# Will this change to a Trainium2 kernel pass its check?

The kernel runs 3 model parts in a row (wan, longf, mobilellm) on the 8 cores of one Trainium2 chip. It is written with Tile and Bass and kept as a source tree under src/, which a build step joins into one file. The check builds it, runs it in the instruction-level simulator with the race detector on, and compares the outputs with a reference. The source before the change passes.

## The change

~~~diff
--- a/src/common/consts.py
+++ b/src/common/consts.py
@@ -20,7 +20,7 @@
         table[even + 1, 1, even] = -1.0
         table[even, 1, even + 1] = 1.0
         self.stage = arena["tables"]
-        fetch(ctx, nc.scalar, "tables", [(self.stage[:], nc.inline_tensor(table, name="pair_tables")[:, :, :])], [self.stage])
+        fetch(ctx, nc.sync, "tables", [(self.stage[:], nc.inline_tensor(table, name="pair_tables")[:, :, :])], [self.stage])
         self.ident, self.turn, self.ones = arena["ident"], arena["turn"], arena["ones"]
         nc.gpsimd.memset(self.ones[:], 1.0)
         self.nc, self.values, self.known = nc, arena["values"], {}
--- a/src/common/order.py
+++ b/src/common/order.py
@@ -5,19 +5,22 @@
 def chain(*stages):
     for s in stages:
         yield from s
-def weave(main, other, lag=0, rate=1.0):
-    owed, step = 0.0, 0
-    for _ in main:
-        step += 1
-        if step > lag:
-            owed += rate
-        while owed >= 1.0 and next(other, other) is not other:
-            owed -= 1.0
+def first(n, stage):
+    for _ in range(n):
+        next(stage, None)
         yield
-    yield from other
-def once(work, *args):
-    work(*args)
-    yield
+def along(main, *lanes):
+    owed = [0.0] * len(lanes)
+    for step, _ in enumerate(main):
+        for n, (stage, first, rate) in enumerate(lanes):
+            if step >= first:
+                owed[n] += rate
+            while owed[n] >= 1.0:
+                owed[n] -= 1.0
+                next(stage, None)
+        yield
+    for stage, _, _ in lanes:
+        yield from stage
 def pipeline(n, *steps):
     for i in range(n + max(skew for skew, _ in steps)):
         for skew, work in steps:
--- a/src/common/stream.py
+++ b/src/common/stream.py
@@ -1,7 +1,7 @@
 from src.common.arena import Buf
 from src.common.types import BF16
 SLOT = 4608
-SLOTS = 10
+SLOTS = 9
 def ring_buf(stages):
     return Buf("ring", (128, SLOT), BF16, stages[0], stages[-1], copies=SLOTS)
 class Load:
--- a/src/mobilellm/layer.py
+++ b/src/mobilellm/layer.py
@@ -20,7 +20,7 @@
     ctx.net.land(ctx.net.post("y2", table, [hold], [y]), ctx.nc.sync)
 def store_rows(ctx):
     store(ctx, ctx.outs[2].rearrange("(g p) d -> p g d", p=128), ctx.arena["m_hold"][:])
-def run(ctx, h):
+def run(ctx, h, stores):
     sent = qkv.project(ctx, h, RING)
     kv_tiles = [ctx.arena["m_kv"], *(t.dsts[0] for t in sent[3:]), sent[2]]
     for t in ctx.net.forward(sent):
@@ -32,5 +32,6 @@
     for name in ("m_kv_near", "m_kv_far", "m_kv_hop"):
         ctx.net.retire(name, ctx.nc.sync)
     x1 = sublayer.attention_out(ctx, mix)
+    stores()
     output(ctx, sublayer.feed_forward(ctx, sublayer.norm(ctx, x1), x1))
 
--- a/src/schedule.py
+++ b/src/schedule.py
@@ -34,17 +34,17 @@
         drain(wan_output.rows(ctx))
         y0 = wan_output.send(ctx, holds[0])
         longf.run(ctx, handed[0])
-        ctx.net.land(y0, nc.sync)
-        ctx.net.retire("y0", nc.sync)
         longf_output.rows(ctx)
         h = mobilellm_handover.columns(ctx)
         mobilellm_handover.rows(ctx)
         y1 = longf_output.send(ctx, holds[1])
-        mobilellm.run(ctx, h)
-        ctx.net.land(y1, nc.sync)
-    store(ctx, outs[0][:, :], holds[0][:, :])
-    store(ctx, outs[1][:, :], holds[1][:, :])
-    mobilellm.store_rows(ctx)
+        def stores():
+            ctx.stream.ahead(99)
+            for i, t in enumerate((y0, y1)):
+                ctx.net.land(t, nc.sync)
+                store(ctx, outs[i][:, :], holds[i][:, :])
+        mobilellm.run(ctx, h, stores)
+        mobilellm.store_rows(ctx)
     for name in list(ctx.net.open):
         ctx.net.retire(name, nc.sync)
 
--- a/src/wan/attention.py
+++ b/src/wan/attention.py
@@ -5,26 +5,29 @@
 from src.common.vectors import wide
 from src.wan.config import HEADS, T
 S, TR, AV = (4, 6), (3,), (2,)
-def attend(ctx, t, keys, values, mix):
+def attend(ctx, keys, values, mix):
     nc, a, vec = ctx.nc, ctx.arena, ctx.vecs["wan"]
     q, rq, ps, p, pT, st, out = a["qT"], a["rq"], {}, {}, {}, {}, {}
-    def scores(i):
-        ps[i] = ctx.banks.take(S, (128, 1024), F32)
+    def scores(u):
+        t, i = divmod(u, HEADS)
+        ps[u] = ctx.banks.take(S, (128, 1024), F32)
         for b, k in enumerate(keys):
-            nc.tensor.matmul(ps[i][:, T * b:T * b + T], q[:, i, 128 * t:128 * t + 128], k[:, i, :], start=True, stop=True)
-    def weights(i):
-        p[i], st[i] = a.next("p"), a.next("st")
-        exponents(ctx, ps[i][:], p[i][:], st[i], rq[:, t:t + 1])
-    def turn(i):
-        divide(ctx, p[i][:], st[i])
-        pT[i] = a.next("pT")
-        flip(ctx, TR, p[i][:], [(128 * b, 128) for b in range(8)], pT[i][:], nc.vector.tensor_copy if i % 3 == 2 else nc.scalar.copy)
-    def sums(i):
+            nc.tensor.matmul(ps[u][:, T * b:T * b + T], q[:, i, 128 * t:128 * t + 128], k[:, i, :], start=True, stop=True)
+    def weights(u):
+        t = u // HEADS
+        p[u], st[u] = a.next("p"), a.next("st")
+        exponents(ctx, ps[u][:], p[u][:], st[u], rq[:, t:t + 1])
+    def turn(u):
+        divide(ctx, p[u][:], st[u])
+        pT[u] = a.next("pT")
+        flip(ctx, TR, p[u][:], [(128 * b, 128) for b in range(8)], pT[u][:], nc.vector.tensor_copy if u % 3 == 2 else nc.scalar.copy)
+    def sums(u):
+        t, i = divmod(u, HEADS)
         g, j = divmod(i, 4)
         if j == 0:
             out[g] = ctx.banks.take(AV, (128, 4, 128), F32)
-        accumulate(nc, out[g][:, j, :], [(v[:, 128 * i:128 * i + 128], pT[i][:, b, :]) for b, v in enumerate(values)])
+        accumulate(nc, out[g][:, j, :], [(v[:, 128 * i:128 * i + 128], pT[u][:, b, :]) for b, v in enumerate(values)])
         if i in (3, 5):
-            nc.vector.tensor_add(mix[:, 4 * g:4 * g + j + 1, :], out[g][:, 0:j + 1, :], wide(vec.col("b_v", 4 * g, j + 1), 128))
-    yield from pipeline(HEADS, (0, scores), (1, weights), (2, turn), (3, sums))
+            nc.vector.tensor_add(mix[t][:, 4 * g:4 * g + j + 1, :], out[g][:, 0:j + 1, :], wide(vec.col("b_v", 4 * g, j + 1), 128))
+    yield from pipeline(2 * HEADS, (0, scores), (1, weights), (2, turn), (3, sums))
 
--- a/src/wan/cross.py
+++ b/src/wan/cross.py
@@ -18,12 +18,12 @@
             w = ctx.stream.get(f"w_cq.{i // 3}", shape=(12, 384))
             at = 128 * (i % 3)
             accumulate(nc, ps[:, j, :], [(w[:, k, at:at + 128], xb[:, k, :]) for k in range(KT)])
-            if j % 2:
+            if j == 1 and g == 0:
                 yield
         rows = slice(4 * g, 4 * g + n)
         nc.vector.tensor_add(cq[:, rows, :], ps[:], wide(vec.col("b_cq", 4 * g, n), 128))
         nc.scalar.activation(sq[:, rows, :], cq[:, rows, :], ACT.Square)
-    yield
+        yield
     ctx.sums[t] = row_sums(ctx, ACC, f"cq{t}", sq, stat, stat_in, [slice(0, 128)])
     yield
 def attend(ctx, t, cq, stat, stat_in, rc, mix):
--- a/src/wan/layer.py
+++ b/src/wan/layer.py
@@ -1,16 +1,14 @@
-from src.common.order import chain, drain, weave
+from src.common.order import along, chain, drain, first
 from src.wan import attention, cross, ffn, ln1, mod, output, proj, reduce, start
 from src.wan.config import HEADS, T
 from src.wan.proj import TURN
 def begin(ctx, fetch_more):
     a = ctx.arena
+    start.inputs(ctx)
     ctx.stream.ahead(3)
-    start.inputs(ctx)
-    ctx.stream.ahead(2)
     start.vectors(ctx)
-    ctx.stream.ahead(4)
+    ctx.stream.ahead(6)
     start.memory_rows(ctx)
-    ctx.stream.ahead(1)
     fetch_more()
     ctx.consts.cast()
     mod.condition(ctx)
@@ -62,19 +60,22 @@
     ctx.q_sums = proj.row_sums(ctx, TURN, "q", sq, a["qstat"], a["qstat_in"], [slice(0, 128), slice(128, 256)])
     ctx.arrivals += ctx.net.forward(ctx.v_sent)
     yield
-def source(ctx):
+def source_keys(ctx):
     a, vec = ctx.arena, ctx.vecs["wan"]
     yield from start.memory(ctx)
     sq, pairs = a.next("sq"), []
     yield from proj.heads(ctx, "w_ck", lambda k: a["memT"][:, k, :], lambda i: a["gg"][:, i:i + 1], lambda i: a["bg"][:, 12 + i:13 + i],
                           lambda i: vec.col("b_ck", i), sq, lambda j, xg: pairs.append(xg))
     t = proj.post_key_sums(ctx, "mstat", sq, "mstat", "mstat_in")
-    yield from proj.values(ctx, "w_cv", lambda t, k: a["memT"][:, k, 128 * t:128 * t + 128], a["cv"])
+    yield
     rk = a.next("rk")
     proj.key_scale(ctx, "mstat", t, "mstat", "mstat_in", rk)
     for j in range(3):
         cross.source_keys(ctx, pairs[j], rk, j)
     yield
+def source_values(ctx):
+    a = ctx.arena
+    yield from proj.values(ctx, "w_cv", lambda t, k: a["memT"][:, k, 128 * t:128 * t + 128], a["cv"])
 def before_attention(ctx, res):
     proj.query_scale(ctx, "q", ctx.q_sums, ctx.arena["qstat"], ctx.arena["qstat_in"], ctx.arena["rq"])
     yield
@@ -88,29 +89,27 @@
     k = keys(ctx)
     for _ in range(HEADS + 2):
         next(k)
-    drain(weave(values(ctx), k, lag=0), queries(ctx))
-    drain(weave(source(ctx), chain(before_attention(ctx, res), prepare), lag=2))
+    drain(along(values(ctx), (k, 0, 1)), queries(ctx))
+    ck, cv = source_keys(ctx), source_values(ctx)
+    drain(along(ck, (before_attention(ctx, res), 2, 1), (prepare, 3, 1)))
     for t in ctx.arrivals:
         net.land(t, nc.tensor)
     k_tiles = [a["k_own"], *ctx.k_in]
     v_rows = [v[:, t, :] for v in (a["v_own"], *ctx.v_in) for t in range(2)]
     mix, xb, cq, stat, stat_in, rc = ([a.next(n) for _ in range(2)] for n in ("mixT", "xb", "cqT", "cstat", "cstat_in", "rc"))
-    drain(attention.attend(ctx, 0, k_tiles, v_rows, mix[0]))
-    drain(weave(attention.attend(ctx, 1, k_tiles, v_rows, mix[1]),
-                chain(reduce.attention_out(ctx, 0, "w_o", mix[0], res[0], xb[0], 2, "in_o"),
-                      cross.queries(ctx, 0, xb[0], cq[0], stat[0], stat_in[0]), reduce.add_bias(ctx, res[0], 2)), rate=1.7))
+    out = [reduce.attention_out(ctx, t, "w_o", mix[t], res[t], xb[t], 2, "in_o") for t in range(2)]
+    query = [cross.queries(ctx, t, xb[t], cq[t], stat[t], stat_in[t]) for t in range(2)]
+    drain(along(attention.attend(ctx, k_tiles, v_rows, mix), (first(2, cv), 2, 0.5), (out[0], 9, 1), (cv, 12, 1)))
     for name in ("k_near", "k_far", "k_hop", "v_near", "v_far", "v_hop"):
-        net.retire(name, nc.vector)
-    mix[0] = a.next("mixT")
-    drain(weave(cross.attend(ctx, 0, cq[0], stat[0], stat_in[0], rc[0], mix[0]),
-                reduce.attention_out(ctx, 1, "w_o", mix[1], res[1], xb[1], 2, "in_o")))
-    xb2 = [a.next("xb") for _ in range(2)]
-    drain(weave(reduce.attention_out(ctx, 0, "w_co", mix[0], res[0], xb2[0], None, "in_co"),
-                chain(cross.queries(ctx, 1, xb[1], cq[1], stat[1], stat_in[1]), reduce.add_bias(ctx, res[1], 2)), lag=2))
-    mix[1] = a.next("mixT")
-    drain(weave(cross.attend(ctx, 1, cq[1], stat[1], stat_in[1], rc[1], mix[1]), ffn.norm(ctx, 0, res[0], xb2[0])))
-    drain(weave(reduce.attention_out(ctx, 1, "w_co", mix[1], res[1], xb2[1], None, "in_co"), ffn.up(ctx, range(0, 9), 0), lag=2, rate=1.5))
-    drain(weave(ffn.norm(ctx, 1, res[1], xb2[1]), reduce.add_bias(ctx, res[0], 1)), ffn.up(ctx, range(0, 9), 1),
+        net.retire(name, nc.sync)
+    mix2, xb2 = [a.next("mixT") for _ in range(2)], [a.next("xb") for _ in range(2)]
+    seek = [cross.attend(ctx, t, cq[t], stat[t], stat_in[t], rc[t], mix2[t]) for t in range(2)]
+    out2 = [reduce.attention_out(ctx, t, "w_co", mix2[t], res[t], xb2[t], None, "in_co") for t in range(2)]
+    drain(query[0], along(seek[0], (chain(reduce.add_bias(ctx, res[0], 2), out[1]), 0, 1)))
+    drain(along(out2[0], (chain(query[1], reduce.add_bias(ctx, res[1], 2)), 2, 1)))
+    drain(along(seek[1], (ffn.norm(ctx, 0, res[0], xb2[0]), 0, 1)))
+    drain(along(out2[1], (ffn.up(ctx, range(0, 9), 0), 2, 1.5)))
+    drain(along(ffn.norm(ctx, 1, res[1], xb2[1]), (reduce.add_bias(ctx, res[0], 1), 0, 1)), ffn.up(ctx, range(0, 9), 1),
           reduce.add_bias(ctx, res[1], 1), ffn.up(ctx, range(9, 18)))
     drain(ffn.down(ctx, res, half_done))
 
--- a/src/wan/ln1.py
+++ b/src/wan/ln1.py
@@ -9,7 +9,7 @@
     x, n, mv, nT = a["x_rows"], a["n_rows"], a["mv"], a["nT"]
     row_stats(ctx, mv[:, t, :], a["bn"][:, t], x[:, t, :], EPS)
     nc.vector.tensor_scalar(n[:, t, :], x[:, t, :], mv[:, t, 0:1], mv[:, t, 1:2], op0=ALU.subtract, op1=ALU.mult)
-    rows_to_cols(ctx, RING, n[:, t], KT, lambda k0, m, ps: nc.scalar.copy(nT[:, t, k0:k0 + m, :], ps[:, :, :]), 6)
+    rows_to_cols(ctx, RING, n[:, t], KT, lambda k0, m, ps: nc.vector.tensor_copy(nT[:, t, k0:k0 + m, :], ps[:, :, :]), 6)
 def residual(ctx, t, res):
     nc = ctx.nc
     rows_to_cols(ctx, RING, ctx.arena["x_rows"][:, t], KT, lambda k0, m, ps: nc.scalar.copy(res[:, k0:k0 + m, :], ps[:, :, :]), 6)
--- a/src/wan/plan.py
+++ b/src/wan/plan.py
@@ -15,7 +15,7 @@
         Buf("x_rows", (128, 2, 1536), BF16, s, "w_mod"), Buf("n_rows", (128, 2, 1536), BF16, s, "w_mod"),
         Buf("bn", (128, 2, 3, 6), F32, s, s), Buf("mv", (128, 2, 2), F32, s, s),
         Buf("nT", (128, 2, KT, 128), BF16, s, "w_mod"),
-        Buf("mem_rows", (128, 2, 1536), BF16, s, "w_mem"), Buf("memT", (128, KT, MEM), BF16, "w_kv", "w_mem"),
+        Buf("mem_rows", (128, 2, 1536), BF16, s, "w_mem"), Buf("memT", (128, KT, MEM), BF16, "w_mem", "w_att"),
         Buf("xres", (128, KT, 128), F32, s, "w_down", copies=2),
         Buf("hT", (128, 2, KT, 128), BF16, "w_mod", "w_q"),
         Buf("cs_rows", (128, 2, 2, 64), BF16, s, "w_mod"), Buf("cs_twice", (128, 2, 2, 128), BF16, s, "w_mod"),
@@ -48,7 +48,7 @@
         Buf("h2T", (128, 2, KT, 128), BF16, "w_ln2", "w_up"),
         Buf("hid", (128, UP_TILES, T), BF16, "w_up", "w_down"),
         Buf("x3T", (128, KT, T), BF16, "w_down", "w_out"), Buf("x3b", (128, 8, 6, 32), BF16, "w_down", "l_qkv"),
-        Buf("y_rows", (128, 2, 1536), BF16, "w_out", "l_out"),
+        Buf("y_rows", (128, 2, 1536), BF16, "w_out", "m_out"),
     ]
 def loads(ins):
     out = []
--- a/src/wan/proj.py
+++ b/src/wan/proj.py
@@ -25,7 +25,7 @@
     nc, a = ctx.nc, ctx.arena
     cos, sin = (a[n][:].unsqueeze(1).broadcast_to([128, 2, T]) for n in ("cosT", "sinT"))
     t1, t2 = a.next("t1"), a.next("t1")
-    nc.gpsimd.tensor_mul(t1[:], xg[:], cos)
+    nc.vector.tensor_mul(t1[:], xg[:], cos)
     ps = ctx.banks.take(TURN, (128, 2, T), F32)
     for j in range(2):
         nc.tensor.matmul(ps[:, j, :], ctx.consts.turn[:], xg[:, j, :], start=True, stop=True)
--- a/src/wan/start.py
+++ b/src/wan/start.py
@@ -5,15 +5,15 @@
 RING = (4, 5, 6, 7)
 def inputs(ctx):
     nc, a, ins = ctx.nc, ctx.arena, ctx.ins
-    fetch(ctx, nc.scalar, "cond", [(a["cond_rows"][:], ins["wan_cond"].rearrange("o (t p) -> (o t) p", p=128))], [a["cond_rows"]])
+    fetch(ctx, nc.sync, "cond", [(a["cond_rows"][:], ins["wan_cond"].rearrange("o (t p) -> (o t) p", p=128))], [a["cond_rows"]])
     x = a["x_rows"]
     fetch(ctx, nc.scalar, "x", [(x[:, t, :], ins["wan_x"][128 * t:128 * t + 128, :]) for t in range(2)], [x])
     ctx.vecs["b_mod"] = Vectors(ctx, "b_", [("b_mod", ins["wan_b_mod"])], nc.scalar)
 def vectors(ctx):
     names = ["b_q", "b_k", "b_ck", "g_qn", "g_kn", "g_ckn", "g_cqn", "b_cq", "b_v", "b_cv", "b_o", "b_co", "b_down", "b_up"]
-    ctx.vecs["wan"] = Vectors(ctx, "w_", [(n, ctx.ins["wan_" + n]) for n in names], ctx.nc.sync)
+    ctx.vecs["wan"] = Vectors(ctx, "w_", [(n, ctx.ins["wan_" + n]) for n in names], ctx.nc.scalar)
     a = ctx.arena
-    fetch(ctx, ctx.nc.sync, "cs", [(a["cs_rows"][:, i], ctx.ins[n].rearrange("(t p) e -> p t e", p=128)) for i, n in enumerate(("wan_cos", "wan_sin"))], [a["cs_rows"]])
+    fetch(ctx, ctx.nc.scalar, "cs", [(a["cs_rows"][:, i], ctx.ins[n].rearrange("(t p) e -> p t e", p=128)) for i, n in enumerate(("wan_cos", "wan_sin"))], [a["cs_rows"]])
 def products(ctx):
     nc, a, v = ctx.nc, ctx.arena, ctx.vecs["wan"]
     v.turn(RING)
~~~

## Review

The change moves loads between queues, shortens the ring to 9 slots, moves the lands of y0 and y1, and reorders the wan stages. The first question is how src/schedule.py orders posts, lands, retires and stores, and which arena and stream it builds.

~~~text
$ cat -n src/schedule.py | sed -n '1,60p'
1	from src.common import consts
2	from src.common.arena import Arena, Banks
3	from src.common.context import Ctx
4	from src.common.exchange import Net
5	from src.common.order import chain, drain
6	from src.common.rank0 import store
7	from src.common.stream import Stream, ring_buf
8	from src.common.types import BF16
9	from src.longf import handover as longf_handover
10	from src.longf import layer as longf
11	from src.longf import output as longf_output
12	from src.longf import plan as longf_plan
13	from src.longf import start as longf_start
14	from src.mobilellm import handover as mobilellm_handover
15	from src.mobilellm import layer as mobilellm
16	from src.mobilellm import plan as mobilellm_plan
17	from src.mobilellm import start as mobilellm_start
18	from src.wan import layer as wan
19	from src.wan import output as wan_output
20	from src.wan import plan as wan_plan
21	def run(tc, ins, outs, sbuf, psum):
22	    nc = tc.nc
23	    stages = wan_plan.STAGES + longf_plan.STAGES + mobilellm_plan.STAGES
24	    arena = Arena(sbuf, [ring_buf(stages), *consts.bufs(stages), *wan_plan.bufs(), *longf_plan.bufs(stages[0]), *mobilellm_plan.bufs(stages[0])], stages)
25	    ctx = Ctx(nc, tc, ins, outs, arena, Banks(psum))
26	    ctx.net, ctx.rank = Net(tc), nc.partition_id()
27	    ctx.stream = Stream(tc, arena, wan_plan.loads(ins) + longf_plan.loads(ins) + mobilellm_plan.loads(ins))
28	    holds = [nc.dram_tensor(f"y{i}_hold", shape, BF16) for i, shape in enumerate(([1024, 1536], [640, 768]))]
29	    with tc.manual_schedule():
30	        ctx.consts = consts.Consts(ctx)
31	        handed = []
32	        wan.run(ctx, lambda: (longf_start.fetches(ctx), mobilellm_start.fetches(ctx)),
33	                chain(longf.prepare(ctx), mobilellm.prepare(ctx)), lambda: handed.append(longf_handover.send(ctx)))
34	        drain(wan_output.rows(ctx))
35	        y0 = wan_output.send(ctx, holds[0])
36	        longf.run(ctx, handed[0])
37	        ctx.net.land(y0, nc.sync)
38	        ctx.net.retire("y0", nc.sync)
39	        longf_output.rows(ctx)
40	        h = mobilellm_handover.columns(ctx)
41	        mobilellm_handover.rows(ctx)
42	        y1 = longf_output.send(ctx, holds[1])
43	        mobilellm.run(ctx, h)
44	        ctx.net.land(y1, nc.sync)
45	    store(ctx, outs[0][:, :], holds[0][:, :])
46	    store(ctx, outs[1][:, :], holds[1][:, :])
47	    mobilellm.store_rows(ctx)
48	    for name in list(ctx.net.open):
49	        ctx.net.retire(name, nc.sync)
~~~

The printed lines show the old order: y0 landed and retired on nc.sync at lines 37 and 38, and the stores stood after the manual_schedule block at lines 45 to 47. The change drops that retire and moves the stores inside. This look asks how src/common/arena.py places buffers by stage and how Banks and copies are rotated, because memT, y_rows and the ring change their lifetime or size.

~~~text
$ cat -n src/common/arena.py | sed -n '1,80p'
1	from dataclasses import dataclass
2	from concourse import bass, mybir
3	BANK = 2048
4	LIMIT = 212_800
5	@dataclass(frozen=True)
6	class Buf:
7	    name: str
8	    shape: tuple
9	    dtype: object
10	    first: str
11	    last: str
12	    copies: int = 1
13	    @property
14	    def slot_bytes(self):
15	        n = 1
16	        for d in self.shape[1:]:
17	            n *= d
18	        return -(-n * mybir.dt.size(self.dtype) // 32) * 32
19	    @property
20	    def bytes(self):
21	        return self.slot_bytes * self.copies
22	def place(bufs, stages):
23	    at = {s: i for i, s in enumerate(stages)}
24	    span = {b.name: (at[b.first], at[b.last]) for b in bufs}
25	    placed = {}
26	    for b in sorted(bufs, key=lambda b: -b.bytes * (1 + span[b.name][1] - span[b.name][0])):
27	        lo, hi = span[b.name]
28	        assert lo <= hi, b.name
29	        taken = sorted((placed[o.name], placed[o.name] + o.bytes) for o in bufs
30	                       if o.name in placed and span[o.name][0] <= hi and lo <= span[o.name][1])
31	        off = 0
32	        for a, z in taken:
33	            if off + b.bytes <= a:
34	                break
35	            off = max(off, z)
36	        assert off + b.bytes <= LIMIT, f"SBUF plan: no room for {b.name}"
37	        placed[b.name] = off
38	    return placed
39	class Arena:
40	    def __init__(self, pool, bufs, stages):
41	        self.pool, self.bufs = pool, {b.name: b for b in bufs}
42	        assert len(self.bufs) == len(bufs), "two buffers of one name"
43	        self.offsets, self.made, self.turn = place(bufs, stages), {}, {}
44	    def __getitem__(self, name):
45	        if name not in self.made:
46	            self.made[name] = self.next(name)
47	        return self.made[name]
48	    def next(self, name):
49	        b = self.bufs[name]
50	        turn = self.turn[name] = self.turn.get(name, -1) + 1
51	        off = self.offsets[name] + b.slot_bytes * (turn % b.copies)
52	        return self.pool.tile(list(b.shape), b.dtype, name=f"{name}_{turn}", offset=off)
53	class Banks:
54	    def __init__(self, pool):
55	        self.pool, self.turn, self.count = pool, {}, 0
56	    def take(self, ring, shape, dtype):
57	        turn = self.turn[ring] = self.turn.get(ring, -1) + 1
58	        self.count += 1
59	        bank = ring[turn % len(ring)]
60	        return self.pool.tile(list(shape), dtype, name=f"ps{self.count}", offset=bank * BANK)
~~~

The arena lines answer the question on placement: first fit by size times span, copies by modulo. The next question is which order src/wan/layer.py issues its stages in before the change, and where tiles are taken.

~~~text
$ cat -n src/wan/layer.py | sed -n '1,80p'
1	from src.common.order import chain, drain, weave
2	from src.wan import attention, cross, ffn, ln1, mod, output, proj, reduce, start
3	from src.wan.config import HEADS, T
4	from src.wan.proj import TURN
5	def begin(ctx, fetch_more):
6	    a = ctx.arena
7	    ctx.stream.ahead(3)
8	    start.inputs(ctx)
9	    ctx.stream.ahead(2)
10	    start.vectors(ctx)
11	    ctx.stream.ahead(4)
12	    start.memory_rows(ctx)
13	    ctx.stream.ahead(1)
14	    fetch_more()
15	    ctx.consts.cast()
16	    mod.condition(ctx)
17	    ln1.normalize(ctx, 0)
18	    ln1.normalize(ctx, 1)
19	    start.products(ctx)
20	    mod.own_part(ctx)
21	    t = mod.post(ctx)
22	    start.rotary(ctx)
23	    res = [a.next("xres") for _ in range(2)]
24	    for i in range(2):
25	        ln1.residual(ctx, i, res[i])
26	    mod.land(ctx, t)
27	    ln1.modulate(ctx)
28	    return res
29	def keys(ctx):
30	    a, nc, vec = ctx.arena, ctx.nc, ctx.vecs["wan"]
31	    sq, sums = a.next("sq"), []
32	    def done(j, xg):
33	        t3 = a.next("t3")
34	        proj.rope(ctx, xg, lambda t1, t2: nc.vector.tensor_add(t3[:], t1[:], t2[:]))
35	        sums.append(t3)
36	    yield from proj.heads(ctx, "w_k", lambda k: a["hT"][:, :, k, :], lambda i: vec.col("g_kn", i), lambda i: a["bg"][:, 6 + i:7 + i],
37	                          lambda i: vec.col("b_k", i), sq, done)
38	    t = proj.post_key_sums(ctx, "kstat", sq, "kstat", "kstat_in")
39	    yield
40	    rk = a.next("rk")
41	    proj.key_scale(ctx, "kstat", t, "kstat", "kstat_in", rk)
42	    wide = rk[:].unsqueeze(1).broadcast_to([128, 2, T])
43	    for j in range(3):
44	        nc.vector.tensor_mul(a["k_own"][:, 2 * j:2 * j + 2, :], sums[j][:], wide)
45	    ctx.k_sent = ctx.net.gather("k", *ctx.k_in, a["k_own"])
46	    yield
47	def values(ctx):
48	    a = ctx.arena
49	    yield from proj.values(ctx, "w_v", lambda t, k: a["hT"][:, t, k, :], a["v_own"])
50	    ctx.v_sent = ctx.net.gather("v", *ctx.v_in, a["v_own"])
51	    yield
52	def queries(ctx):
53	    a, nc, vec = ctx.arena, ctx.nc, ctx.vecs["wan"]
54	    sq = a.next("sq")
55	    def done(j, xg):
56	        proj.rope(ctx, xg, lambda t1, t2: nc.vector.tensor_add(a["qT"][:, 2 * j:2 * j + 2, :], t1[:], t2[:]))
57	    for unit, _ in enumerate(proj.heads(ctx, "w_q", lambda k: a["hT"][:, :, k, :], lambda i: vec.col("g_qn", i),
58	                                        lambda i: a["bg"][:, i:i + 1], lambda i: vec.col("b_q", i), sq, done)):
59	        if unit == 2:
60	            ctx.arrivals = [*ctx.net.forward(ctx.k_sent)]
61	        yield
62	    ctx.q_sums = proj.row_sums(ctx, TURN, "q", sq, a["qstat"], a["qstat_in"], [slice(0, 128), slice(128, 256)])
63	    ctx.arrivals += ctx.net.forward(ctx.v_sent)
64	    yield
65	def source(ctx):
66	    a, vec = ctx.arena, ctx.vecs["wan"]
67	    yield from start.memory(ctx)
68	    sq, pairs = a.next("sq"), []
69	    yield from proj.heads(ctx, "w_ck", lambda k: a["memT"][:, k, :], lambda i: a["gg"][:, i:i + 1], lambda i: a["bg"][:, 12 + i:13 + i],
70	                          lambda i: vec.col("b_ck", i), sq, lambda j, xg: pairs.append(xg))
71	    t = proj.post_key_sums(ctx, "mstat", sq, "mstat", "mstat_in")
72	    yield from proj.values(ctx, "w_cv", lambda t, k: a["memT"][:, k, 128 * t:128 * t + 128], a["cv"])
73	    rk = a.next("rk")
74	    proj.key_scale(ctx, "mstat", t, "mstat", "mstat_in", rk)
75	    for j in range(3):
76	        cross.source_keys(ctx, pairs[j], rk, j)
77	    yield
78	def before_attention(ctx, res):
79	    proj.query_scale(ctx, "q", ctx.q_sums, ctx.arena["qstat"], ctx.arena["qstat_in"], ctx.arena["rq"])
80	    yield
~~~

The ring drops from 10 to 9 slots and stores now calls ahead(99). How does src/common/stream.py choose when a load is issued?

~~~text
$ cat -n src/common/stream.py | sed -n '1,80p'
1	from src.common.arena import Buf
2	from src.common.types import BF16
3	SLOT = 4608
4	SLOTS = 10
5	def ring_buf(stages):
6	    return Buf("ring", (128, SLOT), BF16, stages[0], stages[-1], copies=SLOTS)
7	class Load:
8	    def __init__(self, name, *parts):
9	        self.name, self.parts = name, parts
10	    def issue(self, tc, slot, sem):
11	        with tc.tile_critical(done={(sem, 16 * len(self.parts)): [slot]}):
12	            for where, cols, src in self.parts:
13	                dst = view(slot, *where)
14	                tc.nc.sync.dma_start(out=dst if cols is None else dst[:, :, cols], in_=src).then_inc(sem, 16)
15	class Stream:
16	    def __init__(self, tc, arena, loads):
17	        self.tc, self.arena, self.loads = tc, arena, list(loads)
18	        self.issued, self.slots = 0, {}
19	        self.sems = [tc.alloc_semaphore(f"ring{i}") for i in range(SLOTS)]
20	    def ahead(self, n=1):
21	        for _ in range(min(n, len(self.loads) - self.issued)):
22	            load, slot = self.loads[self.issued], self.arena.next("ring")
23	            load.issue(self.tc, slot, self.sems[self.issued % SLOTS])
24	            self.issued += 1
25	            self.slots[load.name] = slot
26	    def get(self, name, off=0, parts=128, shape=None):
27	        while name not in self.slots:
28	            self.ahead()
29	        return view(self.slots[name], off, parts, shape)
30	def view(slot, off, parts, shape):
31	    n = 1
32	    for d in shape:
33	        n *= d
34	    assert off + n <= SLOT, (off, shape)
35	    flat = slot[0:parts, off:off + n]
36	    return flat if len(shape) == 1 else flat.rearrange("p (a b) -> p a b", a=shape[0])
37	def tall(src, cols):
38	    return src.rearrange("(k p) n -> p k n", p=128)[:, :, cols]
~~~

Stream.py lines 20 to 25 show slots by modulo, with one semaphore per slot and no explicit wait. The question is how many mobilellm loads exist and their order.

~~~text
$ cat -n src/mobilellm/plan.py | sed -n '1,50p'
1	from src.common.arena import Buf
2	from src.common.stream import Load, tall
3	from src.common.types import BF16, F32
4	from src.mobilellm.config import D, FF_TILES, HEADS, KEYS, KT, KV_WIDTH, SEEN, T
5	STAGES = ["m_in", "m_qkv", "m_att", "m_o", "m_norm", "m_ff", "m_down", "m_out"]
6	def bufs(start):
7	    return [
8	        Buf("m_vrows", (18, 128), BF16, start, "w_mem"), Buf("m_vcols", (128, 18), F32, start, "m_norm"),
9	        Buf("m_edge", (128, 3), F32, start, "w_mem"), Buf("m_mask", (128, KEYS), BF16, start, "m_att"),
10	        Buf("m_cs", (128, 2, 32), BF16, start, "m_qkv"),
11	        Buf("l_yb", (128, 5, 6, 32), BF16, "l_out", "m_att"),
12	        Buf("m_in", (128, 4, 6, 32), BF16, "w_kv", "m_in"), Buf("m_rows", (128, SEEN), BF16, "w_kv", "m_o"),
13	        Buf("m_sq", (128, 4, 6, 32), BF16, "m_in", "m_in"), Buf("m_rstd", (128, T), F32, "m_in", "m_in"),
14	        Buf("m_u", (128, 6, T), BF16, "m_in", "m_in"), Buf("m_hT", (128, KT, T), BF16, "m_in", "m_ff"),
15	        Buf("m_t1", (128, 12, 64), F32, "m_qkv", "m_qkv"), Buf("m_t2", (128, 12, 64), F32, "m_qkv", "m_qkv"),
16	        Buf("m_qk", (128, 12, 64), BF16, "m_qkv", "m_qkv"),
17	        Buf("m_q", (128, HEADS, T), BF16, start, "m_att"),
18	        Buf("m_kv", (128, KV_WIDTH), BF16, start, "m_att"), Buf("m_kv_in", (128, KV_WIDTH), BF16, "w_kv", "m_att", copies=3),
19	        Buf("m_p", (128, KEYS), BF16, "m_att", "m_att", copies=3), Buf("m_pT", (128, 4, 3, T), BF16, "m_att", "m_att", copies=2),
20	        Buf("m_st", (128, 4), F32, "m_att", "m_att", copies=6),
21	        Buf("m_mix", (128, 5, T), BF16, "m_att", "m_o"),
22	        Buf("m_part", (128, 1, 384), BF16, "m_o", "m_down", copies=3),
23	        Buf("m_in_o", (128, 1, 384), BF16, "l_down", "m_o", copies=3), Buf("m_in_d", (128, 1, 384), BF16, "m_o", "m_down", copies=3),
24	        Buf("m_x1", (128, D), F32, "m_o", "m_out"), Buf("m_n", (128, D), BF16, "m_norm", "m_norm"),
25	        Buf("m_ss", (128, 2), F32, "m_norm", "m_norm"),
26	        Buf("m_gate", (128, 4, T), BF16, "m_ff", "m_ff", copies=2), Buf("m_hid", (128, FF_TILES, T), BF16, "m_ff", "m_down"),
27	        Buf("m_y", (128, D), BF16, "m_out", "m_out"), Buf("m_hold", (128, 4, D), BF16, "m_att", "m_out"),
28	    ]
29	def loads(ins):
30	    w = {n: ins["mobilellm_w_" + n] for n in ("q", "k", "v", "o", "gate", "up", "down")}
31	    b = (0, 128, (9, 448))
32	    out = [
33	        Load("m_q", ((0, 128, (9, 512)), None, tall(w["q"], slice(0, 512)))),
34	        Load("m_qkv", (b, slice(0, 64), tall(w["q"], slice(512, 576))), (b, slice(64, 256), tall(w["k"], slice(0, 192))),
35	             (b, slice(256, 448), tall(w["v"], slice(0, 192)))),
36	        Load("m_o", ((0, 128, (4, D)), None, tall(w["o"][0:512, :], slice(0, D)))),
37	        Load("m_o_last", ((0, 64, (D,)), None, w["o"][512:576, :])),
38	    ]
39	    for c in range(3):
40	        for n in ("gate", "up"):
41	            out.append(Load(f"m_{n}.{c}", ((0, 128, (9, 512)), None, tall(w[n], slice(512 * c, 512 * c + 512)))))
42	    for c in range(3):
43	        out.append(Load(f"m_down.{c}", ((0, 128, (12, 384)), None, tall(w["down"], slice(384 * c, 384 * c + 384)))))
44	    return out
~~~

The mobilellm lines show six m_gate and m_up loads plus three m_down loads after m_o_last, which equals nine slots. The question is which loads src/mobilellm/sublayer.py reads after attention_out and in which order, since stores with ahead(99) is placed between attention_out and norm.

~~~text
$ cat -n src/mobilellm/sublayer.py | sed -n '1,70p'
1	from src.common.matmul import accumulate
2	from src.common.norms import rsqrt
3	from src.common.order import drain
4	from src.common.residual import share_and_add
5	from src.common.types import ACT, ALU, BF16, F32
6	from src.mobilellm.config import D, EPS, FF_TILES, KT, SEEN, T
7	RING = (0, 1, 2, 3)
8	def _finish(ctx):
9	    return lambda c, part, ps: ctx.nc.scalar.copy(part[:, 0, :], ps)
10	def attention_out(ctx, mix):
11	    nc, a = ctx.nc, ctx.arena
12	    rows, x1 = a["m_rows"], a["m_x1"]
13	    w, last = ctx.stream.get("m_o", shape=(4, D)), ctx.stream.get("m_o_last", 0, 64, (D,))
14	    def product(c):
15	        cols = slice(384 * c, 384 * c + 384)
16	        ps = ctx.banks.take(RING, (T, 384), F32)
17	        accumulate(nc, ps[:], [(mix[:, i, :], w[:, i, cols]) for i in range(4)] + [(mix[0:64, 4, :], last[:, cols])])
18	        return ps[:]
19	    def ahead(c, part):
20	        at = 384 * (c % 2)
21	        nc.vector.tensor_add(x1[:, 384 * c:384 * c + 384], rows[:, at:at + 384], part[:, 0, :])
22	    def add(c, got):
23	        out = x1[:, 384 * c:384 * c + 384]
24	        nc.vector.tensor_add(out, out, got[:, 0, :])
25	    drain(share_and_add(ctx, "m_o", "m_part", "m_in_o", 3, product, _finish(ctx), ahead, add))
26	    return x1
27	def norm(ctx, x1):
28	    nc, a, vec = ctx.nc, ctx.arena, ctx.vecs["mobilellm"]
29	    n, ss, h = a["m_n"], a["m_ss"], a.next("m_hT")
30	    nc.scalar.activation(n[:], x1[:], ACT.Square, accum_out=ss[:, 0:1])
31	    rsqrt(ctx, ss[:, 1:2], ss[:, 0:1], D, EPS)
32	    nc.vector.tensor_scalar(n[:], x1[:], ss[:, 1:2], None, op0=ALU.mult)
33	    for k0, m in ((0, 5), (5, 4)):
34	        ps = ctx.banks.take((4, 5), (128, m, T), BF16)
35	        for j in range(m):
36	            k = k0 + j
37	            nc.tensor.transpose(ps[:, j, :], n[:, 128 * k:128 * k + 128], ctx.consts.ident[:])
38	        for j in range(m):
39	            k = k0 + j
40	            nc.vector.tensor_scalar(h[:, k, :], ps[:, j, :], vec.col("g_m", k), None, op0=ALU.mult)
41	    return h
42	def feed_forward(ctx, h, x1):
43	    nc, a = ctx.nc, ctx.arena
44	    hid, y = a["m_hid"], a["m_y"]
45	    for c in range(3):
46	        both = []
47	        for n in ("gate", "up"):
48	            w = ctx.stream.get(f"m_{n}.{c}", shape=(9, 512))
49	            ps = ctx.banks.take((0, 1, 2, 3, 4, 5, 6, 7), (128, 4, T), F32)
50	            for j in range(4):
51	                accumulate(nc, ps[:, j, :], [(w[:, k, 128 * j:128 * j + 128], h[:, k, :]) for k in range(KT)])
52	            both.append(ps)
53	        gate = a.next("m_gate")
54	        nc.scalar.activation(gate[:], both[0][:], ACT.Silu)
55	        nc.vector.tensor_mul(hid[:, 4 * c:4 * c + 4, :], gate[:], both[1][:])
56	    def product(c):
57	        w = ctx.stream.get(f"m_down.{c}", shape=(12, 384))
58	        ps = ctx.banks.take(RING, (T, 384), F32)
59	        accumulate(nc, ps[:], [(hid[:, i, :], w[:, i, :]) for i in range(FF_TILES)])
60	        return ps[:]
61	    def ahead(c, part):
62	        cols = slice(384 * c, 384 * c + 384)
63	        nc.vector.tensor_add(x1[:, cols], x1[:, cols], part[:, 0, :])
64	    def add(c, got):
65	        cols = slice(384 * c, 384 * c + 384)
66	        nc.vector.tensor_add(y[:, cols], x1[:, cols], got[:, 0, :])
67	    drain(share_and_add(ctx, "m_down", "m_part", "m_in_d", 3, product, _finish(ctx), ahead, add))
68	    return y
~~~

Stores runs after attention_out's readers of m_o. The question is which PSUM rings, posts and lands proj.heads, rope, values, row_sums, post_key_sums and query_scale use, since rope's product moves to nc.vector and the source values now run inside attention.

~~~text
$ cat -n src/wan/proj.py | sed -n '1,80p'
1	from src.common.matmul import accumulate, parts
2	from src.common.norms import column_sums, rsqrt
3	from src.common.types import ACT, ALU, F32
4	from src.wan.config import D, EPS, HEADS, KT, SCALE, T
5	ACC, TURN = (0, 1, 2, 3), (4, 5, 6, 7)
6	def heads(ctx, weight, src, gain, bias_gain, bias, sq, done):
7	    nc, late = ctx.nc, None
8	    for i in range(HEADS):
9	        w = ctx.stream.get(f"{weight}.{i // 3}", shape=(12, 384))
10	        at = 128 * (i % 3)
11	        ps = ctx.banks.take(ACC, (128, T), F32)
12	        pieces = len(src(0).shape) - 1
13	        accumulate(nc, ps[:] if pieces == 1 else parts(ps[:], 2), [(w[:, k, at:at + 128], src(k)) for k in range(KT)])
14	        if i % 2 == 0:
15	            xg = ctx.arena.next("xg")
16	        nc.scalar.activation(xg[:, i % 2, :], ps[:], ACT.Identity, bias=bias_gain(i), scale=gain(i))
17	        nc.scalar.activation(sq[:, i, :], ps[:], ACT.Square, bias=bias(i))
18	        if late is not None:
19	            done(*late)
20	        late = (i // 2, xg) if i % 2 else None
21	        yield
22	    done(*late)
23	    yield
24	def rope(ctx, xg, emit):
25	    nc, a = ctx.nc, ctx.arena
26	    cos, sin = (a[n][:].unsqueeze(1).broadcast_to([128, 2, T]) for n in ("cosT", "sinT"))
27	    t1, t2 = a.next("t1"), a.next("t1")
28	    nc.gpsimd.tensor_mul(t1[:], xg[:], cos)
29	    ps = ctx.banks.take(TURN, (128, 2, T), F32)
30	    for j in range(2):
31	        nc.tensor.matmul(ps[:, j, :], ctx.consts.turn[:], xg[:, j, :], start=True, stop=True)
32	    nc.vector.tensor_mul(t2[:], ps[:], sin)
33	    emit(t1, t2)
34	def post_key_sums(ctx, name, sq, stat, stat_in):
35	    nc, a = ctx.nc, ctx.arena
36	    ps = ctx.banks.take(ACC, (128, T), F32)
37	    column_sums(ctx, ps[:], [sq[:, i, :] for i in range(HEADS)])
38	    nc.scalar.copy(a[stat][:], ps[:])
39	    return ctx.net.swap(name, a[stat_in], a[stat])
40	def key_scale(ctx, name, t, stat, stat_in, out):
41	    nc, a = ctx.nc, ctx.arena
42	    ctx.net.land(t, nc.vector)
43	    nc.vector.tensor_add(out[:], a[stat][:], a[stat_in][:])
44	    ctx.net.retire(name, nc.vector)
45	    rsqrt(ctx, out[:], out[:], D, EPS)
46	def row_sums(ctx, ring, name, sq, stat, stat_in, tokens):
47	    nc = ctx.nc
48	    ps = ctx.banks.take(ring, (128, len(tokens)), F32)
49	    for j, tok in enumerate(tokens):
50	        accumulate(nc, ps[:, j:j + 1], [(sq[:, i, tok], ctx.consts.ones[:, 0:1]) for i in range(HEADS)])
51	    nc.vector.tensor_copy(stat[:], ps[:])
52	    return ctx.net.swap(name, stat_in, stat)
53	def query_scale(ctx, name, t, stat, stat_in, out):
54	    nc = ctx.nc
55	    ctx.net.land(t, nc.vector)
56	    nc.vector.tensor_add(out[:], stat[:], stat_in[:])
57	    ctx.net.retire(name, nc.vector)
58	    rsqrt(ctx, out[:], out[:], D, EPS, factor=SCALE)
59	def values(ctx, weight, src, out):
60	    nc = ctx.nc
61	    for c in range(2):
62	        w = ctx.stream.get(f"{weight}.{c}", shape=(12, 384))
63	        for t in range(2):
64	            ps = ctx.banks.take(ACC, (128, 384), F32)
65	            accumulate(nc, ps[:], [(src(t, k), w[:, k, :]) for k in range(KT)])
66	            nc.scalar.copy(out[:, t, 384 * c:384 * c + 384], ps[:])
67	            yield
~~~

New hazard: values in proj.py takes banks 0 to 3, including AV bank 2 that attention keeps open over up to four heads. The question is how pipeline, drain and weave order their yields.

~~~text
$ cat -n src/common/order.py | sed -n '1,30p'
1	def drain(*stages):
2	    for s in stages:
3	        for _ in s:
4	            pass
5	def chain(*stages):
6	    for s in stages:
7	        yield from s
8	def weave(main, other, lag=0, rate=1.0):
9	    owed, step = 0.0, 0
10	    for _ in main:
11	        step += 1
12	        if step > lag:
13	            owed += rate
14	        while owed >= 1.0 and next(other, other) is not other:
15	            owed -= 1.0
16	        yield
17	    yield from other
18	def once(work, *args):
19	    work(*args)
20	    yield
21	def pipeline(n, *steps):
22	    for i in range(n + max(skew for skew, _ in steps)):
23	        for skew, work in steps:
24	            if 0 <= i - skew < n:
25	                work(i - skew)
26	        yield
~~~

Which rings does all of src/wan take, so that the turn of w_cv can be counted?

~~~text
$ grep -rnE '\(([0-7], )+[0-7]?\)|\([0-7],\)|banks\.take|[^a-zA-Z]RING[^a-zA-Z]' src/wan
src/wan/proj.py:5:ACC, TURN = (0, 1, 2, 3), (4, 5, 6, 7)
src/wan/proj.py:11:        ps = ctx.banks.take(ACC, (128, T), F32)
src/wan/proj.py:29:    ps = ctx.banks.take(TURN, (128, 2, T), F32)
src/wan/proj.py:36:    ps = ctx.banks.take(ACC, (128, T), F32)
src/wan/proj.py:48:    ps = ctx.banks.take(ring, (128, len(tokens)), F32)
src/wan/proj.py:64:            ps = ctx.banks.take(ACC, (128, 384), F32)
src/wan/reduce.py:6:ACC = (0, 1)
src/wan/reduce.py:10:        ps = ctx.banks.take(ACC, (128, 4, 128), F32)
src/wan/cross.py:8:S, TR, AV, ACC = (4, 5, 6, 7), (3,), (2,), (0, 1)
src/wan/cross.py:14:    for g, n in ((0, 4), (1, 2)):
src/wan/cross.py:15:        ps = ctx.banks.take(ACC, (128, n, 128), F32)
src/wan/cross.py:33:        ps[u], st[u] = ctx.banks.take(S, (128, 2, 256), F32), a.next("st")
src/wan/cross.py:54:            out[g] = ctx.banks.take(AV, (128, 4, 128), F32)
src/wan/output.py:6:    for k0 in (0, 6):
src/wan/output.py:8:            ps = ctx.banks.take((4, 5, 6, 7), (128, 6, 128), BF16)
src/wan/start.py:5:RING = (4, 5, 6, 7)
src/wan/start.py:19:    v.turn(RING)
src/wan/start.py:32:            rows_to_cols(ctx, RING, twice[:, i, t, :], 1, lambda k0, n, ps: nc.vector.tensor_copy(out[:, 128 * t:128 * t + 128], ps[:, 0, :]))
src/wan/start.py:40:        rows_to_cols(ctx, RING, a["mem_rows"][:, t], KT, lambda k0, n, ps: nc.scalar.copy(cols[:, k0:k0 + n, :], ps[:, :, :]), 6)
src/wan/mod.py:8:    ps = ctx.banks.take((4, 5, 6, 7), (128, 12), BF16)
src/wan/mod.py:11:    ctx.vecs["b_mod"].turn((4, 5, 6, 7))
src/wan/mod.py:14:    cond, ps = a["condT"], ctx.banks.take((0,), (128, 9), F32)
src/wan/attention.py:7:S, TR, AV = (4, 6), (3,), (2,)
src/wan/attention.py:12:        ps[i] = ctx.banks.take(S, (128, 1024), F32)
src/wan/attention.py:25:            out[g] = ctx.banks.take(AV, (128, 4, 128), F32)
src/wan/attention.py:27:        if i in (3, 5):
src/wan/ffn.py:8:ACC = (0, 1, 2, 3, 4, 5, 6, 7)
src/wan/ffn.py:13:    ps = ctx.banks.take((3,), (128, 128), F32)
src/wan/ffn.py:22:    ps = ctx.banks.take((3,), (128, 128), F32)
src/wan/ffn.py:39:            ps = ctx.banks.take(ACC, (128, T), F32)
src/wan/ffn.py:43:            ps = ctx.banks.take(ACC, (128, 128), F32)
src/wan/ffn.py:53:        ps = ctx.banks.take(ACC, (128, 2, T), F32)
src/wan/ln1.py:6:RING = (4, 5, 6, 7)
src/wan/ln1.py:12:    rows_to_cols(ctx, RING, n[:, t], KT, lambda k0, m, ps: nc.scalar.copy(nT[:, t, k0:k0 + m, :], ps[:, :, :]), 6)
src/wan/ln1.py:15:    rows_to_cols(ctx, RING, ctx.arena["x_rows"][:, t], KT, lambda k0, m, ps: nc.scalar.copy(res[:, k0:k0 + m, :], ps[:, :, :]), 6)
~~~

The question is which rings src/common takes, above all in column_sums, flip and the column turns, since a take of banks 0 to 3 there would move the turn.

~~~text
$ grep -rnE 'banks\.take|\(([0-7], )+[0-7]\)|def flip|def rows_to_cols|def turn|def exponents|def column_sums|def swap|def pair_lines|def gather|def forward|def fetch' src/common
src/common/transpose.py:2:def rows_to_cols(ctx, ring, rows, tiles, emit, per_bank=8):
src/common/transpose.py:6:        ps = ctx.banks.take(ring, (128, n, p), BF16)
src/common/vectors.py:19:    def turn(self, ring):
src/common/vectors.py:21:        ps = self.ctx.banks.take(ring, (128, 128), BF16)
src/common/layernorm.py:5:    ps = ctx.banks.take(ring, (128, t), F32)
src/common/layernorm.py:12:    ps = ctx.banks.take(ring, (128, t), F32)
src/common/exchange.py:5:GROUPS = (2, 4, 6)
src/common/exchange.py:81:    def swap(self, name, dst, src, line=None):
src/common/exchange.py:83:    def pair_lines(self, n):
src/common/exchange.py:89:    def gather(self, name, near, far, hop, src):
src/common/exchange.py:92:    def forward(self, gathered):
src/common/fetch.py:1:def fetch(ctx, engine, name, pairs, tiles):
src/common/softmax.py:2:def exponents(ctx, ps, p, st, scale):
src/common/softmax.py:15:def flip(ctx, ring, p, blocks, out, copy):
src/common/softmax.py:17:    ps = ctx.banks.take(ring, (128, len(blocks), m), BF16)
src/common/norms.py:7:def column_sums(ctx, out, tiles):
~~~

Before w_cv proj.py takes its four-bank ring 24 times: 6, 1, 4, 6, 6 and 1 for keys, sums, values, queries, source heads and sums; unit 2 then meets bank 2 at step 12, after the add of sums 9. The takes in src/common use a ring that the caller passes in. The question is which rings longf takes in prepare and elsewhere, for the turn count.

~~~text
$ grep -rnE 'banks\.take|\(([0-7], )+[0-7]?\)|RING|Buf\(|STAGES|def prepare|^(D|T|W|HEADS|KT|[A-Z_]+)(, [A-Z_]+)* =' src/longf
src/longf/handover.py:2:BLOCK = 32
src/longf/handover.py:3:FIRST = 384
src/longf/config.py:1:D, T, TILE = 768, 160, 80
src/longf/config.py:2:KT = D // 128
src/longf/config.py:3:HEADS, HD = 6, 64
src/longf/config.py:4:OWN = HEADS * HD
src/longf/config.py:5:FF_TILES = 12
src/longf/config.py:6:EPS = 1e-5
src/longf/config.py:7:SCALE = 0.125
src/longf/config.py:8:REACH = 128
src/longf/config.py:9:WINDOW = 5 * TILE
src/longf/config.py:10:FAR = -1e30
src/longf/output.py:8:        ps = ctx.banks.take((4, 5, 6, 7), (TILE, KT, 128), BF16)
src/longf/layer.py:3:RING = (0, 1, 2, 3, 4, 5, 6, 7)
src/longf/layer.py:4:def prepare(ctx):
src/longf/layer.py:5:    ctx.vecs["longf"].turn((4, 5, 6, 7))
src/longf/layer.py:12:    qkv.project(ctx, RING)
src/longf/plan.py:5:STAGES = ["l_in", "l_qkv", "l_att", "l_o", "l_norm", "l_up", "l_down", "l_out"]
src/longf/plan.py:8:        Buf("l_vrows", (64, 128), BF16, start, "w_mem"), Buf("l_vcols", (128, 64), F32, start, "l_out"),
src/longf/plan.py:9:        Buf("l_edge", (128, 2), F32, start, "w_mem"), Buf("l_mask", (TILE, 2, WINDOW), BF16, start, "l_att"),
src/longf/plan.py:10:        Buf("l_in", (128, 5, KT, 32), BF16, "w_kv", "l_in"), Buf("l_x", (128, KT, T), BF16, "l_in", "l_o"),
src/longf/plan.py:11:        Buf("l_q", (128, HEADS, T), BF16, start, "l_att"),
src/longf/plan.py:12:        Buf("l_k", (128, 3, T), BF16, "l_qkv", "l_att"), Buf("l_v", (TILE, 2, 384), BF16, "l_qkv", "l_att"),
src/longf/plan.py:13:        Buf("l_k_in", (128, 2, 3, T), BF16, "w_kv", "l_att"), Buf("l_v_in", (TILE, 2, 2, 384), BF16, "w_kv", "l_att"),
src/longf/plan.py:14:        Buf("l_p", (TILE, WINDOW), BF16, "l_att", "l_att", copies=3), Buf("l_pT", (TILE, 5, TILE), BF16, "l_att", "l_att", copies=3),
src/longf/plan.py:15:        Buf("l_st", (TILE, 4), F32, "l_att", "l_att", copies=6),
src/longf/plan.py:16:        Buf("l_mix", (128, 3, T), BF16, "l_att", "l_o"),
src/longf/plan.py:17:        Buf("l_part", (128, 3, T), BF16, "l_o", "l_down", copies=2),
src/longf/plan.py:18:        Buf("l_in_o", (128, 3, T), BF16, "w_down", "l_o", copies=2), Buf("l_in_d", (128, 3, T), BF16, "l_o", "l_down", copies=2),
src/longf/plan.py:19:        Buf("l_z", (128, KT, T), F32, "l_o", "l_out"), Buf("l_zb", (128, KT, T), BF16, "l_o", "l_out"),
src/longf/plan.py:20:        Buf("l_mean", (128, T), F32, "l_o", "l_out"), Buf("l_rstd", (128, T), F32, "l_o", "l_out"),
src/longf/plan.py:21:        Buf("l_x1", (128, KT, T), BF16, "l_norm", "l_down"),
src/longf/plan.py:22:        Buf("l_hid", (128, FF_TILES, T), BF16, "l_up", "l_down"),
src/longf/plan.py:23:        Buf("l_y", (128, KT, T), BF16, "l_out", "l_out"), Buf("l_rows", (TILE, 2, 768), BF16, "l_out", "m_out"),
src/longf/sublayer.py:8:RING = (0, 1, 2, 3)
src/longf/sublayer.py:14:        ps = ctx.banks.take(RING, (128, 3, T), F32)
src/longf/sublayer.py:28:    centered(ctx, (0, 1), z, zb, a.next("l_mean"), a.next("l_rstd"), z, zb, D, EPS, 3)
src/longf/sublayer.py:41:        ps = ctx.banks.take((0, 1, 2, 3, 4, 5, 6, 7), (128, T), F32)
src/longf/attention.py:6:S, TR, AV = (4, 5, 6, 7), (2, 3), (0, 1)
src/longf/attention.py:15:        ps[u] = ctx.banks.take(S, (TILE, WINDOW), F32)
(45 lines in all)
~~~

Longf.prepare turns on banks 4 to 7. The question is what src/common/softmax.py does inside exponents and flip, since unit 3 of w_cv meets bank 3 of TR at step 13 and needs flip to write and read its bank within one step.

~~~text
$ cat -n src/common/softmax.py | sed -n '1,30p'
1	from src.common.types import ACT, ALU, AXIS, BF16
2	def exponents(ctx, ps, p, st, scale):
3	    nc = ctx.nc
4	    nmax, nbias, total = (st[:, j:j + 1] for j in range(3))
5	    nc.vector.tensor_reduce(nmax, ps, axis=AXIS.X, op=ALU.max, negate=True)
6	    if isinstance(scale, float):
7	        nc.vector.tensor_scalar(nbias, nmax, scale, None, op0=ALU.mult)
8	    else:
9	        nc.vector.tensor_mul(nbias, nmax, scale)
10	    nc.scalar.activation(p, ps, ACT.Exp, bias=nbias, scale=scale, accum_out=total)
11	def divide(ctx, p, st):
12	    nc = ctx.nc
13	    nc.vector.reciprocal(st[:, 3:4], st[:, 2:3])
14	    nc.vector.tensor_scalar(p, p, st[:, 3:4], None, op0=ALU.mult)
15	def flip(ctx, ring, p, blocks, out, copy):
16	    nc, m, n = ctx.nc, p.shape[0], blocks[0][1]
17	    ps = ctx.banks.take(ring, (128, len(blocks), m), BF16)
18	    for b, (a, _) in enumerate(blocks):
19	        nc.tensor.transpose(ps[:n, b, :], p[:, a:a + n], ctx.consts.ident[:m, :m])
20	    copy(out, ps[:n, :, :])
21	def masked_scores(ctx, ps, q, keys, mask):
22	    nc, m = ctx.nc, ps.shape[0]
23	    for k, at, n in keys:
24	        nc.tensor.matmul(ps[:, at:at + n], q, k, start=at == 0, stop=False)
25	    nc.tensor.matmul(ps[:], ctx.consts.ident[:m, :m], mask[:m, :], start=False, stop=True)
~~~

Softmax.py lines 15 to 20 show flip write and copy its bank within one step. For w_cv on banks 2 and 3 and for the nine loads of ahead(99) the lines read show no conflict; the full first-fit placement stays open. Does the changed kernel pass the check?

## Verdict

1. The change reorders wan, interleaves w_cv with attention, uses nine ring slots, moves retires to nc.sync and stores into mobilellm.
2. The risk that weighs most is PSUM bank 2: AV keeps it open over up to four heads, and proj.values also rotates through it.
3. The four-bank ring has 6+1+4+6+6+1 = 24 earlier takes, so w_cv units 0 to 3 get banks 0, 1, 2, 3.
4. Units 0 and 1 run at steps 3 and 5; unit 2 runs at step 12, after sums(9) has issued its add; unit 3 meets bank 3 after flip's copy. No cycle.
5. ahead(99) issues six gate and up plus three down loads, nine in all, after the m_o readers.
6. y_rows now lasts to m_out for its final retire.
7. Open: SBUF first fit was not computed in full. The ring frees 9216 bytes and memT or y_rows adds 6144, so it likely fits.

Forecast: passes.

## The check

~~~text
tile_stack_wan_longf_mobilellm.py: 50 modules, 1668 lines
Relative error of output 0 in the simulator: 2.445e-03
Relative error of output 1 in the simulator: 4.971e-03
Relative error of output 2 in the simulator: 5.856e-03
1 passed
~~~

## What the pass rests on

The check passed with output errors of 2.445e-03, 4.971e-03 and 5.856e-03, but a pass does not say why. The choice under test is the start step 12 of the cv lane in src/wan/layer.py. Does one step earlier make the third w_cv product and the open AV tile wait on each other in bank 2?

Start step 12 guards PSUM bank 2. The third w_cv product takes that bank after 24 + 2 takes of the ring. At step 12, sums(9) has written the last head of the AV tile and issued the add that reads it. At step 11 the sums have come no further than sums(8), so the product's first write would wait for the AV tile's last use, while sums(9) stands behind it in the tensor engine's fixed order. The build should report a deadlock.

~~~diff
--- a/src/wan/layer.py
+++ b/src/wan/layer.py
@@ -99,7 +99,7 @@
     mix, xb, cq, stat, stat_in, rc = ([a.next(n) for _ in range(2)] for n in ("mixT", "xb", "cqT", "cstat", "cstat_in", "rc"))
     out = [reduce.attention_out(ctx, t, "w_o", mix[t], res[t], xb[t], 2, "in_o") for t in range(2)]
     query = [cross.queries(ctx, t, xb[t], cq[t], stat[t], stat_in[t]) for t in range(2)]
-    drain(along(attention.attend(ctx, k_tiles, v_rows, mix), (first(2, cv), 2, 0.5), (out[0], 9, 1), (cv, 12, 1)))
+    drain(along(attention.attend(ctx, k_tiles, v_rows, mix), (first(2, cv), 2, 0.5), (out[0], 9, 1), (cv, 11, 1)))
     for name in ("k_near", "k_far", "k_hop", "v_near", "v_far", "v_hop"):
         net.retire(name, nc.sync)
     mix2, xb2 = [a.next("mixT") for _ in range(2)], [a.next("xb") for _ in range(2)]
~~~

The build fails in Tile's scheduler with a deadlock on a tile slot: the third w_cv product's PSUM tile waits for the open AV tile in bank 2, whose last matmul comes later on the tensor engine.

~~~text
tile_stack_wan_longf_mobilellm.py: 50 modules, 1668 lines
E   concourse.bass_interp.DeadlockException: Deadlock detected!
E   Tile ps84_5909 (needed by I-5910, InstMatmult from src/common/matmul.py:4) is waiting for a slot of tag 'offset=4096 bytes=2048 bufs=1 align_bytes=32' of pool 'banks' (bufs=1); all of that tag's slots are held by ps76_4947.
E   If the tiles on a line above must be live at the same time, raise bufs= for their tag or give some of them another tag.
E   If tiles on the same bytes must be live at the same time, give one of them other bytes, for example with offset= or a larger ring window.
Core 0 deadlocked waiting for tile slot ps84_5909 (space=PSUM, bytes=262144, tag=Some("offset=4096 bytes=2048 bufs=1 align_bytes=32_banks_98")) in I-5910
(cores stuck: [0]; every core's waits and its program are in check.log)
1 failed
~~~

## Why

The change runs w_cv products between attention steps in src/wan/layer.py. After 24 earlier takes of the ring of banks 0 to 3 in src/wan/proj.py, the third w_cv product falls on PSUM bank 2, where src/wan/attention.py keeps its AV tiles. With the cv lane starting at step 12, that product is written after sums(9) has issued the open AV tile's last matmuls and its add. With start 11 it is written before sums(9), and Tile's scheduler refused the build: ps84 waited for the slot at offset 4096, bank 2, held by ps76. The runs do not isolate the ring, the retires on nc.sync or the moved stores. The kernel built where the w_cv product on bank 2 was written with no AV tile open there, and failed where it came between an AV tile's matmuls.

Read before the verdict: src/schedule.py:1-60, src/common/arena.py:1-80, src/wan/layer.py:1-80, src/common/stream.py:1-80, src/mobilellm/plan.py:1-50, src/mobilellm/sublayer.py:1-70, src/wan/proj.py:1-80, src/common/order.py:1-30, src/common/softmax.py:1-30.
